# Will this change to a Trainium2 kernel pass its check?

The kernel runs 3 model parts in a row (ditl, santa, persimmon) on the 8 cores of one Trainium2 chip. It is written with Tile and Bass and kept as a source tree under src/, which a build step joins into one file. The check builds it, runs it in the instruction-level simulator with the race detector on, and compares the outputs with a reference. The source before the change passes.

## The change

~~~diff
--- a/src/ditl/layer.py
+++ b/src/ditl/layer.py
@@ -26,11 +26,12 @@
     env.nc.vector.memset(m.v[:], 1.0)
     landing = [getattr(m, f"{n}{g}")[:] for n in ("z", "xs", "mixes", "h2p", "ffp") for g in range(2)]
     with env.tc.collective(replica_groups=ALL, shared_outs=landing, sems=10) as cc:
-        attention_half(env, cc)
-        feed_forward_half(env, cc, load_next, load_keys)
-def attention_half(env, cc):
+        attention_half(env, cc, load_next)
+        feed_forward_half(env, cc, load_keys)
+def attention_half(env, cc, load_next):
     nc, m = env.nc, env.ditl
     pack = start(env)
+    load_next(env)
     c = consts.build(env)
     mod.silu(env, m)
     ln.first(env, m)
@@ -60,12 +61,11 @@
         exchange.scatter(cc, 4 + g, mixes[:], mix[:], "R p (S i) -> S p R i")
     env.stream.behind(m.mix0)
     weights.down(env, (2,))
-def feed_forward_half(env, cc, load_next, load_keys):
+def feed_forward_half(env, cc, load_keys):
     m, stream = env.ditl, env.stream
-    out.first(env, m)
+    out.first(env, m, lambda s: fold.gains(env, env.santa, s))
     stream.behind(m.mix1)
     santa_weights.projections(env)
-    load_next(env)
     out.second(env, m)
     weights.down(env, (3,), paced=True)
     load_keys(env, (1,), 2)
--- a/src/ditl/out.py
+++ b/src/ditl/out.py
@@ -36,7 +36,7 @@
     residual(env, m, s, g, x1, both(m, "xl")[g], m.gate0, PIECES[i], bank, count)
     norm.stats(env.nc, s, x1[:, PIECES[i]], work(m, g), i)
     s.free(s.dve, m.work, *env.arena.banks(BANKS[g][i]))
-def first(env, m):
+def first(env, m, meanwhile):
     nc = env.nc
     with section(env, "a_out0", 0) as s:
         for i in range(2):
@@ -47,8 +47,9 @@
         nc.scalar.preload_act_table(ACT.Gelu_apprx_tanh)
     with section(env, "a_columns1", 2) as s:
         mod.columns(env, m, s)
+        meanwhile(s)
     with section(env, "a_level0", 1) as s:
-        fill = iter((4, 0, 1, 1, 1))
+        fill = iter((1, 0, 1, 1, 1))
         level(env, m, s, 0, lambda: [warm.one(env, 7) for _ in range(next(fill))])
         s.free(s.pe, env.consts.ones, env.consts.blocks, *env.arena.banks(7))
 def level(env, m, s, g, idle=lambda: None):
--- a/src/santa/fold.py
+++ b/src/santa/fold.py
@@ -6,17 +6,27 @@
 def load(env, m):
     nc = env.nc
     for i, name in enumerate(("santa_g_a", "santa_b_a")):
-        for a in range(2):
-            nc.sync.dma_start(out=m.ga[:, i, a].rearrange("p (h k) -> p h k", h=2), in_=env.ins[name][1024 * a : 1024 * a + 1024].rearrange("(h p k) -> p h k", p=128, k=4))
+        nc.sync.dma_start(out=m.grow[32 * i : 32 * i + 1, :], in_=env.ins[name][:].unsqueeze(0))
     pack = columns.Pack(m.rows)
     for name in ("b_q", "b_k", "b_v", "b_up", "g_m", "b_m"):
         pack.load(nc.sync, name, env.ins["santa_" + name])
     return pack
+def gains(env, m, s):
+    nc = env.nc
+    for i in range(2):
+        ps = env.arena.bank(5 + i)
+        for tile in range(16):
+            first = 512 * (tile // 4) + tile % 4
+            last = nc.tensor.matmul(ps[:, tile : tile + 1], m.grow[32 * i : 32 * i + 1, first : first + 509 : 4], env.consts.ones[32 * i : 32 * i + 1, 0:1], start=True, stop=True)
+    nc.vector.wait_ge(s.pe.sem, s.pe.up(last))
+    for i in range(2):
+        for dst in (m.ga, m.ga32):
+            s.dve.up(nc.vector.tensor_copy(dst[:, i].rearrange("p a k -> p (a k)"), env.arena.bank(5 + i)[:, 0:16]))
+    s.free(s.pe, m.grow, env.consts.ones)
+    s.free(s.dve, m.ga, m.ga32, *env.arena.banks(5, 6))
 def weights(env, m):
     nc, wkv, wq = env.nc, env.stream.get("b_kv"), env.stream.get("b_q")
     with section(env, "b_fold", 1) as s:
-        s.dve.up(nc.vector.tensor_copy(m.ga32[:], m.ga[:]))
-        nc.vector.wait_ge(s.dve.sem, s.dve.n)
         for k in range(8):
             for i, (w1, w2, view) in enumerate((
                 (wq[:, 0, k, :], wq[:, 1, k, :], lambda t: t),
@@ -25,7 +35,7 @@
                 n = s.dve.up(nc.vector.tensor_scalar_mul(view(m.fold[:, i, :]), w2, m.ga32[:, 0, 1, k : k + 1]))
                 nc.vector.wait_ge(s.dve.sem, n)
                 s.dve.up(nc.vector.scalar_tensor_tensor(out=view(m.wf[:, k, 256 * i : 256 * i + 256]), in0=w1, scalar=m.ga32[:, 0, 0, k : k + 1], in1=view(m.fold[:, i, :]), op0=MUL, op1=ADD))
-        s.free(s.dve, m.ga, m.ga32, m.fold, m.wf, wkv, wq)
+        s.free(s.dve, m.ga32, m.fold, m.wf, wkv, wq)
 def bias(env, m):
     nc, wkv, wq, ps = env.nc, env.stream.get("b_kv"), env.stream.get("b_q"), env.arena.bank(6)
     with section(env, "b_bias", 0) as s:
--- a/src/santa/layer.py
+++ b/src/santa/layer.py
@@ -80,6 +80,7 @@
             give(cc, 0, m, 0, i)
         env.stream.behind(*(getattr(m, f"po0{n}") for n in range(4)))
         weights.down(env, range(1, 4))
+        warm.up(env, 8, 7, 0)
         ffn.up_first(env, m, env.b_up)
         env.stream.pause()
         out.sums(env, m, 0, 0, x, 0)
--- a/src/santa/plan.py
+++ b/src/santa/plan.py
@@ -4,6 +4,7 @@
 SLOTS = [A + (100 + 8 * i) * KB for i in range(12)]
 TABLE = {
     "wf": ([128, 8, 512], BF16, A + 44 * KB),
+    "grow": ([64, 2048], BF16, A + 96 * KB),
     "ga": ([128, 2, 2, 8], BF16, A + 58 * KB + 512),
     "ga32": ([128, 2, 2, 8], F32, A + 58 * KB + 576),
     "fold": ([128, 2, 256], F32, A + 59 * KB),
~~~

## Review

This look is to find how src/santa/plan.py places ga, ga32 and their neighbours in bytes, and what A is.

~~~text
$ cat -n src/santa/plan.py | sed -n '1,80p'
1	from src.common.types import BF16, F32, KB
2	A = 4 * KB
3	T = A + 196 * KB
4	SLOTS = [A + (100 + 8 * i) * KB for i in range(12)]
5	TABLE = {
6	    "wf": ([128, 8, 512], BF16, A + 44 * KB),
7	    "ga": ([128, 2, 2, 8], BF16, A + 58 * KB + 512),
8	    "ga32": ([128, 2, 2, 8], F32, A + 58 * KB + 576),
9	    "fold": ([128, 2, 256], F32, A + 59 * KB),
10	    "rows": ([44, 128], BF16, A + 43 * KB),
11	    "cols": ([128, 44], F32, T + 6688),
12	    "bias": ([128, 4], F32, T + 6880),
13	    "work": ([128, 64], F32, A + 8 * KB),
14	    "brow": ([128, 1024], BF16, A),
15	    **{f"xn{g}": ([128, 512], BF16, A + (6 + g) * KB) for g in range(2)},
16	    **{f"xt{g}": ([128, 8, 48], BF16, A + 40 * KB + 768 * g) for g in range(2)},
17	    "xs0": ([128, 8, 8, 48], BF16, A + 12 * KB),
18	    "xs1": ([128, 8, 8, 48], BF16, A + 18 * KB),
19	    "kv": ([128, 2, 96], BF16, A + 42 * KB),
20	    "kvs": ([128, 8, 2, 96], BF16, A + 64 * KB),
21	    "q": ([128, 2, 768], BF16, A + 28 * KB),
22	    "kt": ([128, 768], BF16, A + 31 * KB),
23	    "vt": ([128, 768], BF16, A + 32 * KB + 512),
24	    "v": ([128, 6, 128], BF16, A + 34 * KB),
25	    "p": ([128, 3, 768], BF16, A + 18 * KB),
26	    "pt": ([128, 2, 768], BF16, A + 24 * KB),
27	    "mixq": ([128, 2, 128], BF16, A + 67 * KB),
28	    "nm": ([128, 12], F32, A + 67 * KB + 512),
29	    "sums": ([128, 12], F32, A + 67 * KB + 576),
30	    "rec": ([128, 12], F32, A + 67 * KB + 640),
31	    "mix0": ([128, 2, 384], BF16, A + 3 * KB + 512),
32	    "mix1": ([128, 2, 384], BF16, A + 2 * KB),
33	    **{f"po1{i}": ([128, 3, 512], BF16, SLOTS[5 + i // 2] + i % 2 * 3 * KB) for i in range(4)},
34	    **{f"po0{i}": ([128, 3, 512], BF16, A + (18, 21, 28, 31)[i] * KB) for i in range(4)},
35	    **{f"zo{g}{i}": ([128, 3, 512], BF16, SLOTS[10 - 2 * g + i // 2] + i % 2 * 3 * KB) for g in range(2) for i in range(4)},
36	    "x11": ([128, 1024], F32, A + 12 * KB),
37	    "x10": ([128, 1024], F32, A + 16 * KB),
38	    "xn21": ([128, 1024], BF16, A + 36 * KB),
39	    "xn20": ([128, 1024], BF16, A + 2 * KB),
40	    "h21a": ([128, 10, 48], BF16, A + 24 * KB),
41	    "h21b": ([128, 6, 48], BF16, A + 24 * KB + 960),
42	    "h20": ([128, 16, 48], BF16, A + 25 * KB + 512),
43	    "h2s1a": ([128, 8, 10, 48], BF16, A + 40 * KB),
44	    "h2s1b": ([128, 8, 6, 48], BF16, A + 47 * KB + 512),
45	    "h2s0": ([128, 8, 16, 48], BF16, A + 52 * KB),
46	    **{f"hid{g}{i}": ([128, 2, 384], BF16, A + (28 + 6 * g) * KB + 1536 * i) for g in range(2) for i in range(4)},
47	    **{f"part1{i}": ([128, 3, 512], BF16, (A + 20 * KB, SLOTS[11], SLOTS[11] + 3 * KB)[i]) for i in range(3)},
48	    **{f"part0{i}": ([128, 3, 512], BF16, A + (52 + 3 * i) * KB) for i in range(3)},
49	    **{f"z{i}": ([128, 3, 512], BF16, A + (64 + 3 * i) * KB) for i in range(4)},
50	    **{f"{n}{ab}": ([128, 2 - i, 512], BF16, A + (at + 2 * i) * KB) for n, at in (("part03", 61), ("z3", 73)) for i, ab in enumerate("ab")},
51	    "ya": ([128, 512], BF16, A + 5 * KB),
52	    "yb": ([128, 512], BF16, A + 6 * KB),
53	    **{f"yo{i}": ([128, 512], BF16, A + (24 + i) * KB) for i in range(4)},
54	}
~~~

src/santa/plan.py gives ga at A + 58 KB + 512 and ga32 64 bytes above it; the added grow row covers A + 96 KB to A + 100 KB (2048 BF16), just under SLOTS[0]. This look is to find what surrounds the changed calls in the ditl layer.

~~~text
$ cat -n src/ditl/layer.py | sed -n '1,80p'
1	from src.common import bias, columns, consts, exchange, tokens, warm
2	from src.common.types import ACT, ALL
3	from src.ditl import attention, ffn, ln, mod, out, plan, qkv, weights
4	from src.santa import fold
5	from src.santa import weights as santa_weights
6	def start(env):
7	    nc, m = env.nc, env.ditl
8	    nc.scalar.preload_act_table(ACT.Tanh)
9	    runs = tokens.own_rows(env.ins["ditl_x"], env.pid)
10	    for i, eng in ((2, nc.scalar), (0, nc.sync), (1, nc.scalar), (3, nc.sync)):
11	        p, n, rows = runs[i]
12	        eng.dma_start(out=m.x[p : p + n, :], in_=rows)
13	        if i == 2:
14	            mod.load(env, m)
15	    weights.mod(env, 0)
16	    qkv.load(env, m)
17	    weights.qkv(env)
18	    mod.load_first(env, m)
19	    pack = columns.Pack(m.rows)
20	    for name in ("b_mod", "b_up"):
21	        pack.load(nc.sync, name, env.ins["ditl_" + name])
22	    bias.load(nc.sync, m.brow, [env.ins[name][:] for name in ("ditl_b_o", "ditl_b_down")])
23	    return pack
24	def run(env, load_next, load_keys):
25	    m = env.ditl = env.arena.table("a", plan.TABLE)
26	    env.nc.vector.memset(m.v[:], 1.0)
27	    landing = [getattr(m, f"{n}{g}")[:] for n in ("z", "xs", "mixes", "h2p", "ffp") for g in range(2)]
28	    with env.tc.collective(replica_groups=ALL, shared_outs=landing, sems=10) as cc:
29	        attention_half(env, cc)
30	        feed_forward_half(env, cc, load_next, load_keys)
31	def attention_half(env, cc):
32	    nc, m = env.nc, env.ditl
33	    pack = start(env)
34	    c = consts.build(env)
35	    mod.silu(env, m)
36	    ln.first(env, m)
37	    exchange.gather(cc, 0, m.z0[:], m.part0[:], "R i f -> S R (i f)")
38	    for g, xs in enumerate((m.xs0, m.xs1)):
39	        exchange.gather(cc, 1 + g, xs[:], m.xt[:, g], "R p k i -> S p R k i")
40	    consts.build_rest(env)
41	    ln.split(env, m)
42	    qkv.prepare(env, m)
43	    qkv.fold(env, m, 1)
44	    pack.turn(nc, env.arena.bank(7), c.ident)
45	    pack.out(nc, m.bmod[:], "b_mod", "b_up")
46	    consts.build_sums(env)
47	    warm.up(env, 14, 5)
48	    qkv.first(env, m)
49	    attention.early(env, m)
50	    qkv.second(env, m)
51	    env.stream.behind(m.xt)
52	    weights.mod(env, 1)
53	    weights.out(env)
54	    weights.up(env, range(4))
55	    weights.down(env, (0, 1))
56	    mod.second(env, m)
57	    exchange.gather(cc, 3, m.z1[:], m.part1[:], "R i f -> S R (i f)")
58	    attention.run(env, m)
59	    for g, (mix, mixes) in enumerate(((m.mix0, m.mixes0), (m.mix1, m.mixes1))):
60	        exchange.scatter(cc, 4 + g, mixes[:], mix[:], "R p (S i) -> S p R i")
61	    env.stream.behind(m.mix0)
62	    weights.down(env, (2,))
63	def feed_forward_half(env, cc, load_next, load_keys):
64	    m, stream = env.ditl, env.stream
65	    out.first(env, m)
66	    stream.behind(m.mix1)
67	    santa_weights.projections(env)
68	    load_next(env)
69	    out.second(env, m)
70	    weights.down(env, (3,), paced=True)
71	    load_keys(env, (1,), 2)
72	    exchange.to_partner(env, cc, 6, m.h2p0[:], m.h20[:])
73	    ffn.up(env, m, 0, 0, (0, 1), 0, {12: lambda s: out.level(env, m, s, 1)})
74	    ffn.up(env, m, 1, 0, (4, 6), 1, {8: lambda s: ln.turn(env, m, s, 1)})
75	    exchange.to_partner(env, cc, 7, m.h2p1[:], m.h21[:])
76	    fold.weights(env, env.santa)
77	    ffn.up(env, m, 0, 1, (7, 5), 2)
78	    ffn.up(env, m, 1, 1, (0, 1), 0)
79	    santa_weights.up(env, range(4), paced=True)
80	    ffn.down_partner(env, m)
~~~

The same plan lines leave open who else lies at A + 96 KB while the ditl layer runs. This look is to find the ditl placements, and which of them touch A + 58 KB or A + 96 KB.

~~~text
$ cat -n src/ditl/plan.py | sed -n '1,80p'
1	from src.common.types import BF16, F32, KB
2	A = 4 * KB
3	TABLE = {
4	    "x": ([128, 1024], BF16, A),
5	    "xn": ([128, 1024], BF16, A + 6 * KB),
6	    **{f"{n}{g}": ([128, 512], t, A + (at + size * g) * KB) for g in range(2) for n, t, at, size in (
7	        ("x1", F32, 2, 2), ("xn", BF16, 6, 1), ("y", BF16, 10, 1), ("ffp", BF16, 38, 1), ("xl", BF16, 70, 1), ("ffs", BF16, 78, 1), ("tmp", F32, 80, 2))},
8	    **{f"gate{i}": ([128, 512], F32, A + (68 + 4 * i) * KB) for i in range(2)},
9	    "work": ([128, 64], F32, A + 8 * KB),
10	    "own": ([128, 32], F32, A + 8 * KB + 256),
11	    "cond": ([1, 128], BF16, A + 40 * KB),
12	    "th": ([1, 128], F32, A + 41 * KB),
13	    "srow": ([1, 128], BF16, A + 42 * KB),
14	    "sc": ([128, 1], BF16, A + 8 * KB + 448),
15	    "cols": ([128, 48], F32, A + 8 * KB + 480),
16	    "bmod": ([128, 64], F32, A + 8 * KB + 672),
17	    "rows": ([64, 128], BF16, A + 9 * KB + 32),
18	    "part0": ([16, 128], BF16, A + 9 * KB + 288),
19	    "part1": ([32, 128], BF16, A + 9 * KB + 544),
20	    "pt": ([128, 2, 8, 512], BF16, A + 12 * KB),
21	    "xs0": ([128, 8, 8, 64], BF16, A + 12 * KB),
22	    "xs1": ([128, 8, 8, 64], BF16, A + 20 * KB),
23	    **{f"hid{i}": ([128, 8, 128], BF16, A + (28 + 2 * i) * KB) for i in range(4)},
24	    "wf": ([128, 3, 8, 128], BF16, A + 28 * KB),
25	    "xt": ([128, 2, 8, 64], BF16, A + 34 * KB),
26	    "sh": ([128, 8], BF16, A + 36 * KB),
27	    "bm1": ([128, 2, 8], BF16, A + 36 * KB + 32),
28	    "qkb": ([128, 2], F32, A + 36 * KB + 64),
29	    "b3": ([1, 3, 128], BF16, A + 36 * KB + 128),
30	    "vrow": ([1, 128], BF16, A + 36 * KB + 896),
31	    "brow": ([128, 1024], BF16, A + 76 * KB),
32	    "q": ([128, 2, 2, 8, 64], BF16, A + 44 * KB),
33	    "k": ([128, 2, 2, 8, 64], BF16, A + 48 * KB),
34	    "v": ([128, 8, 2, 65], BF16, A + 52 * KB),
35	    "mw": ([128, 4, 128], BF16, A + 54 * KB + 256),
36	    "mixq": ([128, 8, 128], BF16, A + 55 * KB + 256),
37	    "rec": ([128, 4, 4], F32, A + 57 * KB + 256),
38	    "mx": ([128, 2, 4], F32, A + 57 * KB + 320),
39	    "mix0": ([128, 512], BF16, A + 58 * KB),
40	    "mix1": ([128, 512], BF16, A + 59 * KB),
41	    **{f"mixes{g}": ([128, 8, 64], BF16, A + (60 + g) * KB) for g in range(2)},
42	    **{f"h2{p}{g}": ([128, 8, 64], BF16, A + (62 + 2 * i + g) * KB) for i, p in enumerate(("", "p")) for g in range(2)},
43	    "z0": ([8, 2048], BF16, A + 84 * KB),
44	    "z1": ([8, 4096], BF16, A + 88 * KB),
45	}
~~~

src/ditl/plan.py ends at z1, A + 88 KB with 4096 BF16, so at A + 96 KB; no ditl tensor of the table lies at A + 96 KB to A + 100 KB. mix0 of ditl covers A + 58 KB to A + 59 KB, over ga and ga32. The plan lines do not show how sections and banks run in the ditl output code. This look is to find the banks that out.first and level use, and where the new gains call stands between them.

~~~text
$ cat -n src/ditl/out.py | sed -n '1,80p'
1	from src.common import bias, norm, warm
2	from src.common.section import section
3	from src.common.types import ACT, ADD, MUL
4	from src.ditl import config as cfg
5	from src.ditl import ln, mod
6	PIECES = (slice(0, 256), slice(256, 512))
7	BANKS = ((0, 1), (6, 5))
8	def both(m, name):
9	    return [getattr(m, f"{name}{g}") for g in range(2)]
10	def work(m, g):
11	    return m.work[:, 32 * g : 32 * g + 32]
12	def start(env, m, bank, row, cols):
13	    for h in range(2):
14	        part = slice(512 * h + cols.start, 512 * h + cols.stop)
15	        bias.start(env.nc, bank[64 * h : 64 * h + 64], env.consts.ones, m.brow, row, part, skip_group_check=True)
16	def product(env, m, s, g, i):
17	    nc, cols, bank = env.nc, PIECES[i], env.arena.bank(BANKS[g][i])[:, 0:256]
18	    ws, mixes = [env.stream.get(f"a_o{j}") for j in range(2)], (m.mixes0, m.mixes1)[g]
19	    start(env, m, bank, 0, cols)
20	    for r in range(8):
21	        for h in range(2):
22	            w = ws[r // 4][:, r % 4, 512 * h + cols.start : 512 * h + cols.stop]
23	            last = nc.tensor.matmul(bank[64 * h : 64 * h + 64], mixes[:, r], w, start=False, stop=r == 7, skip_group_check=True)
24	    n = s.pe.up(last)
25	    s.free(s.pe, *ws, mixes, m.brow, env.consts.ones)
26	    return bank, n
27	def residual(env, m, s, g, out, x, gate, cols, bank, count):
28	    nc, tmp = env.nc, both(m, "tmp")[g]
29	    nc.vector.wait_ge(s.pe.sem, count)
30	    for dst, a, b, op in ((tmp, bank, gate[:, cols], MUL), (out, tmp[:, cols], x[:, cols], ADD)):
31	        n = s.dve.up(nc.vector.tensor_tensor(out=dst[:, cols], in0=a, in1=b, op=op))
32	        nc.vector.wait_ge(s.dve.sem, n)
33	    s.free(s.dve, tmp, x, out, gate)
34	def add(env, m, s, g, i, bank, count):
35	    x1 = both(m, "x1")[g]
36	    residual(env, m, s, g, x1, both(m, "xl")[g], m.gate0, PIECES[i], bank, count)
37	    norm.stats(env.nc, s, x1[:, PIECES[i]], work(m, g), i)
38	    s.free(s.dve, m.work, *env.arena.banks(BANKS[g][i]))
39	def first(env, m):
40	    nc = env.nc
41	    with section(env, "a_out0", 0) as s:
42	        for i in range(2):
43	            add(env, m, s, 0, i, *product(env, m, s, 0, i))
44	        norm.aggregate(nc, s, work(m, 0), 2)
45	        s.free(s.dve, m.work)
46	        mod.gate(env, m, s, 1, 4, nc.scalar)
47	        nc.scalar.preload_act_table(ACT.Gelu_apprx_tanh)
48	    with section(env, "a_columns1", 2) as s:
49	        mod.columns(env, m, s)
50	    with section(env, "a_level0", 1) as s:
51	        fill = iter((4, 0, 1, 1, 1))
52	        level(env, m, s, 0, lambda: [warm.one(env, 7) for _ in range(next(fill))])
53	        s.free(s.pe, env.consts.ones, env.consts.blocks, *env.arena.banks(7))
54	def level(env, m, s, g, idle=lambda: None):
55	    c, x1, xn, power = env.consts, both(m, "x1")[g], both(m, "xn")[g], (env.consts.power1, env.consts.power5)[g]
56	    norm.level(env.nc, s, xn[:], [x1[:]], work(m, g), 2, cfg.EPS, c.minus_half, power, c.pairs32, env.arena.bank(3), idle)
57	    s.free(s.pe, c.pairs32)
58	    s.free(s.dve, x1, xn, m.work, power, *env.arena.banks(3))
59	    s.free(s.pool, power, c.minus_half)
60	def second(env, m):
61	    with section(env, "a_out1", 2) as s:
62	        counts = [product(env, m, s, 1, 0)]
63	        ln.turn(env, m, s, 0)
64	        counts.append(product(env, m, s, 1, 1))
65	        for i in range(2):
66	            add(env, m, s, 1, i, *counts[i])
67	        norm.aggregate(env.nc, s, work(m, 1), 2)
68	        s.free(s.dve, m.work)
~~~

Hazards: mix0 overlap, banks 5 and 6 against BANKS[1], engine order, and grow rows. This look asks what s.free does.

~~~text
$ cat -n src/common/section.py | sed -n '1,26p'
1	from contextlib import contextmanager
2	ENGINES = ("pe", "act", "dve", "pool", "sp")
3	class Count:
4	    def __init__(self, sem):
5	        self.sem, self.n = sem, 0
6	    def up(self, inst, by=1):
7	        inst.then_inc(self.sem, by)
8	        self.n += by
9	        return self.n
10	class Section:
11	    def __init__(self, sems, done):
12	        self.done = done
13	        for name, sem in zip(ENGINES, sems):
14	            setattr(self, name, Count(sem))
15	    def free(self, count, *tensors, at=None):
16	        self.done.setdefault((count.sem, count.n if at is None else at), []).extend(t[:] for t in tensors)
17	@contextmanager
18	def section(env, name, which=0):
19	    done = {}
20	    s = Section(env.sems[which], done)
21	    with env.tc.tile_critical(name=name, done=done):
22	        yield s
23	        for e in ENGINES:
24	            c = getattr(s, e)
25	            if c.n:
26	                done.setdefault((c.sem, c.n), [])
~~~

src/common/section.py lines 19 to 26 hand frees to tile_critical with a dictionary of semaphore counts; each section starts its counts from 0. The section file left open how tile_critical finds accesses. This look asks which docs pages describe it.

~~~text
$ grep -rnE tile_critical docs
(library or docs, not printed)
~~~

The docs hits include docs/trainium-docs/programming-models/02-tile.md lines 118 to 140. This look asks what a critical section with done waits for.

~~~text
$ cat -n docs/trainium-docs/programming-models/02-tile.md | sed -n '114,185p'
(library or docs, not printed)
~~~

For sections with done=, 02-tile.md lines 137 to 180 say that a body instruction is held by Tile until preceding work on its operands is done, that at the edges of a body it orders tensors placed by alloc_sbuf_tensor_at on shared bytes under different names like one tensor, that order inside a body is left to the kernel, and that listed values have to be true. Signals and handshakes have exceptions there. This look asks what load_next in the santa layer loads, and who turns its rows.

~~~text
$ cat -n src/santa/layer.py | sed -n '1,80p'
1	from src.common import exchange, warm
2	from src.common.section import section
3	from src.common.types import ACT, ALL
4	from src.ditl import layer as ditl
5	from src.persimmon import layer as persimmon
6	from src.persimmon import weights as persimmon_weights
7	from src.santa import attention, ffn, fold, ln, out, plan, qkv, weights
8	def load(env):
9	    env.santa = env.arena.table("b", plan.TABLE)
10	    env.pack_b = fold.load(env, env.santa)
11	def early(env):
12	    nc, m = env.nc, env.santa
13	    env.pack_b.turn(nc, env.arena.bank(3), env.consts.ident)
14	    fold.bias(env, m)
15	def give(cc, slot, m, g, i):
16	    nb = out.ORDER[i]
17	    zs = [getattr(m, f"zo{g}{n}")[:] for n in out.ORDER[i - 1 : i + 1]] if i % 2 else None
18	    exchange.scatter(cc, slot + i // 2, getattr(m, f"zo{g}{nb}")[:], getattr(m, f"po{g}{nb}")[:], "R (S i) t f -> S (R i) t f", i=16, wait=i % 2 == 1, acquire=zs)
19	def attention_half(env):
20	    tc, m, x, c = env.tc, env.santa, (env.ditl.y0, env.ditl.y1), env.consts
21	    landing = [m.xs0[:], m.xs1[:], m.kvs[:], env.y0_all[:, :, :, :]] + [getattr(m, f"zo1{n}")[:] for n in range(4)]
22	    with tc.collective(replica_groups=ALL, shared_outs=landing, sems=7) as cc:
23	        later, earlier = ln.First(env, m, 1, c.power2), ln.First(env, m, 0, c.power0)
24	        work = lambda g: out.work(m, g)
25	        ditl.down(env, 1, 2, work)
26	        ditl.down(env, 0, 0, work, {(0, 9): later.level, (1, 15): later.turn})
27	        exchange.gather(cc, 0, m.xs1[:], m.xt1[:], "R p k i -> S p R k i")
28	        with section(env, "b_level0", 1) as s:
29	            fill = iter((4,))
30	            earlier.level(s, lambda: [warm.one(env, 4) for _ in range(next(fill, 0))])
31	            s.free(s.pe, c.ones, c.blocks, *env.arena.banks(4))
32	        early(env)
33	        with section(env, "b_turn0", 1) as s:
34	            earlier.turn(s)
35	            env.nc.scalar.preload_act_table(ACT.Exp)
36	        env.pack_b.out(env.nc, m.cols[:], "b_q", "b_m")
37	        fold.bias_out(env, m)
38	        qkv.keys_values(env, m)
39	        exchange.gather(cc, 1, m.kvs[:], m.kv[:], "R p k t -> S p R k t")
40	        exchange.settle(env, m.kv)
41	        exchange.gather(cc, 2, m.xs0[:], m.xt0[:], "R p k i -> S p R k i")
42	        ditl.finish(env, cc, (5, 6))
43	        out.load(env, m)
44	        persimmon.load(env)
45	        env.stream.behind(m.xt0, m.kv)
46	        weights.out(env)
47	        persimmon_weights.keys(env, (0, 2))
48	        qkv.later(env, m)
49	        qkv.order(env, m)
50	        attention.run(env, m, out.Products(env, m, 1, (1, 3, 5)))
51	        persimmon.turn_keys(env, range(4, 8), 1, (0, 1, 2, 3))
52	        for i in range(4):
53	            give(cc, 3, m, 1, i)
54	        env.stream.behind(*(getattr(m, f"po1{n}") for n in range(4)))
55	        weights.down(env, (0,))
56	    at = {name: env.pack_b.at[name][0] for name in env.pack_b.at}
57	    env.b_up, gains = at["b_up"], (at["g_m"], at["b_m"])
58	    landing = [getattr(m, f"zo0{n}")[:] for n in range(4)] + [m.h2s1a[:], m.h2s1b[:], m.h2s0[:]]
59	    with tc.collective(replica_groups=ALL, shared_outs=landing, sems=6) as cc:
60	        rest, one, two = out.Products(env, m, 0, (6, 7)), ln.Second(env, m, 1, c.power3), ln.Second(env, m, 0, c.power4)
61	        out.sums(env, m, 1, 0, x, 1)
62	        with section(env, "b_ln2", 0) as s:
63	            out.add(env, m, s, 1, 1, x)
64	            one.spread(s)
65	            turns = iter((2, 2, 2, 0))
66	            one.level(s, lambda: rest.run(s, next(turns), dve=False))
67	            env.nc.tensor.wait_ge(s.dve.sem, s.dve.n)
68	            one.turn(s, gains)
69	            s.free(s.dve, *env.arena.banks(0))
70	            s.free(s.act, m.cols, *env.arena.banks(2))
71	            rest.free_own(s)
72	        exchange.gather(cc, 2, m.h2s1a[:], m.h21a[:], "R p k i -> S p R k i")
73	        exchange.settle(env, m.h21a)
74	        exchange.gather(cc, 5, m.h2s1b[:], m.h21b[:], "R p k i -> S p R k i")
75	        out.products(env, rest, 6, 1, (4, 5, 6, 7))
76	        persimmon.coefficients(env)
77	        persimmon.turn_keys(env, (*range(4), *range(8, 12)), 0, (0, 1, 2, 3))
78	        out.add_bias(env, m, 1, 6, hold_pool=True)
79	        for i in range(4):
80	            give(cc, 0, m, 0, i)
~~~

santa load fills rows at A + 43 KB and grow. This look asks where the weight stream places its pieces, in particular against A + 43 KB and A + 96 KB.

~~~text
$ cat -n src/common/stream.py | sed -n '1,43p'
1	from src.common.types import BF16, KB
2	SLOT = 8 * KB
3	SLOTS = 12
4	RING = 104 * KB
5	CACHE = 80 * KB
6	class Stream:
7	    def __init__(self, env):
8	        self.env, self.loads = env, {}
9	        self.sems = [env.tc.alloc_semaphore(f"slot{i}") for i in range(SLOTS + 3)]
10	        self.gate, self.held = env.tc.alloc_semaphore("gate"), 0
11	        self.paused = env.tc.alloc_semaphore("paused")
12	    def behind(self, *sources):
13	        sp = self.env.nc.sync
14	        with self.env.tc.tile_critical(name="behind", done={(self.paused, 1): [t[:] for t in sources]}):
15	            sp.clobber_nop([sp.lower_ap(t[:]) for t in sources])
16	            sp.nop().then_inc(self.paused, 1)
17	    def sent(self, source):
18	        self.held += 1
19	        self.behind(source)
20	    def pause(self):
21	        self.held += 1
22	        with self.env.tc.tile_critical(name="pause", done={(self.paused, 1): []}):
23	            self.env.nc.sync.wait_ge(self.gate, self.held)
24	            self.env.nc.sync.nop().then_inc(self.paused, 1)
25	    def close(self):
26	        self.behind(*{t.name: t for t in self.loads.values()}.values())
27	    def go(self, engine):
28	        engine.nop().then_inc(self.gate, 1)
29	    def load(self, name, shape, srcs, slot, paced=False):
30	        at = RING + slot * SLOT if slot < SLOTS else CACHE + (slot - SLOTS) * SLOT
31	        t = self.env.arena.place(f"w_{name}", shape, BF16, at)
32	        parts, done, sem = srcs(t), {}, self.sems[slot]
33	        with self.env.tc.tile_critical(name=f"load_{name}", done=done):
34	            for view, src in parts:
35	                if paced:
36	                    self.held += 1
37	                    self.env.nc.sync.wait_ge(self.gate, self.held)
38	                self.env.nc.sync.dma_start(out=view, in_=src).then_inc(sem, 16)
39	            done[(sem, 16 * len(parts))] = [t[:]]
40	        self.loads[name] = t
41	        return t
42	    def get(self, name):
43	        return self.loads[name]
~~~

src/common/stream.py lines 2, 3, 5 and 30 place slot 14 at 80 + 2 x 8 = 96 KB to 104 KB, and grow is at 4 + 96 = 100 KB to 104 KB, so slot 14 shares its bytes. In gains, the sixteen matmuls of rows 0 precede those of rows 32. This look asks which docs lines say whether matmuls in different PE row tiles can finish out of order.

~~~text
$ grep -rnE 'row tile|row-tile|row group|row tiles' docs
(library or docs, not printed)
~~~

The hits say that small-K matmuls with operands sliced onto distinct row groups can run at the same time, and they advise a separate PSUM bank for each row tile. This look asks who in persimmon loads through the stream and into which slot.

~~~text
$ grep -rnE 'slot|stream\.|SLOT|KEYS|KB' src/persimmon
src/persimmon/proj.py:5:    wq, wk, wv = (env.stream.get(f"c_w{n}") for n in "qkv")
src/persimmon/layer.py:25:def share(env, cc, slot, slot2):
src/persimmon/layer.py:27:    exchange.scatter(cc, slot, m.hp[:], m.h[:].rearrange("p k t -> p (k t)"), "R (S i) f -> S (R i) f", i=16)
src/persimmon/layer.py:28:    exchange.gather(cc, slot2, m.hs[:].rearrange("p k t -> p (k t)"), m.hp[112:128, :], "R i f -> S (R i) f")
src/persimmon/layer.py:29:def share_rows(env, cc, slot):
src/persimmon/layer.py:31:    exchange.from_core_7(env, cc, slot, m.xr[:], lambda r: ys[r // 2 % 2][64 * (r // 4) : 64 * (r // 4) + 48, (r % 2) * 256 : (r % 2 + 1) * 256])
src/persimmon/layer.py:71:def mix(env, cc, slot):
src/persimmon/layer.py:72:    exchange.gather(cc, slot, env.persimmon.mixes[:], env.persimmon.mix[:], "R p k t -> S p R k t")
src/persimmon/layer.py:73:def output(env, slot):
src/persimmon/layer.py:76:    return slot, [m.ys[:, r, :] for r in range(8)], m.y[:], m.ys[:]
src/persimmon/values.py:22:    nc, o, v = env.nc, env.arena.bank(1), env.stream.get(f"c_v{j}")
src/persimmon/plan.py:1:from src.common.types import BF16, F32, KB
src/persimmon/plan.py:2:A = 4 * KB
src/persimmon/plan.py:3:T = A + 196 * KB
src/persimmon/plan.py:5:    "xn": ([128, 1024], BF16, A + 34 * KB),
src/persimmon/plan.py:6:    "h": ([128, 16, 48], BF16, A + 38 * KB),
src/persimmon/plan.py:7:    "hs": ([128, 16, 48], BF16, A + 40 * KB),
src/persimmon/plan.py:8:    "hp": ([128, 768], BF16, A + 41 * KB + 512),
src/persimmon/plan.py:11:    "qd": ([48, 4, 2, 64], BF16, A + 3 * KB),
src/persimmon/plan.py:12:    "v": ([48, 4, 64], BF16, A + 39 * KB + 512),
src/persimmon/plan.py:13:    "rot": ([48, 2, 4, 64], F32, A + 26 * KB),
src/persimmon/plan.py:14:    "t2": ([48, 2, 4, 64], F32, A + 10 * KB),
src/persimmon/plan.py:15:    "sel": ([128, 192, 8], F32, A + 40 * KB),
src/persimmon/plan.py:16:    "px": ([128, 24, 9, 8], BF16, A + 46 * KB),
src/persimmon/plan.py:17:    "rec": ([128, 192], F32, A + 50 * KB),
src/persimmon/plan.py:18:    "u": ([128, 192], BF16, A + 51 * KB),
src/persimmon/plan.py:19:    "vp": ([64, 192], F32, A + 34 * KB),
src/persimmon/plan.py:20:    "mixes": ([128, 8, 2, 48], BF16, A + 36 * KB + 512),
src/persimmon/plan.py:21:    "ys": ([48, 8, 256], BF16, A + 20 * KB),
src/persimmon/plan.py:30:    "e9": ([128, 24, 9], F32, A + 34 * KB + 768),
src/persimmon/plan.py:31:    "small": ([128, 4, 32], F32, A + 35 * KB + 608),
src/persimmon/plan.py:32:    "mix": ([128, 2, 48], BF16, A + 9 * KB + 256),
src/persimmon/plan.py:33:    "gb": ([128, 2, 16], BF16, A + 9 * KB + 448),
src/persimmon/plan.py:34:    "gains": ([48, 2, 64], BF16, A + 9 * KB + 512),
src/persimmon/plan.py:35:    "angle": ([48, 2, 16], BF16, A + 9 * KB + 768),
src/persimmon/plan.py:37:    "sf": ([48, 2, 32], F32, A + 8 * KB + 512),
src/persimmon/plan.py:38:    "work": ([128, 32], F32, A + 8 * KB + 768),
src/persimmon/plan.py:40:    "ss": ([48, 24], F32, A + 9 * KB),
src/persimmon/weights.py:5:        env.stream.load(f"c_k{j}", [128, 8, 512], lambda t: [(t[:, g : g + n], w[:, 8 * j + g : 8 * j + g + n, :]) for g in range(0, 8, n)], 12 + j, paced > 0)
src/persimmon/weights.py:9:        env.stream.load(f"c_v{j}", [128, 8, 512], lambda t, j=j: [(t[:], w[:, 8 * j : 8 * j + 8, :])], slot=(8, 0, 1)[j])
(45 lines in all)
~~~

src/persimmon/weights.py line 5 puts key piece j in slot 12 + j, so c_k2 shares bytes with grow; src/santa/layer.py line 47 loads it after ditl's halves on SP. c_k2 follows the listed free of grow. The doubt on completion order across row tiles remains. This look asks which lines of the tensor engine page treat row tiles.

~~~text
$ grep -rnE '⚠️.*(tile|order)|race detector|program order' docs/trainium-docs/engines/01-tensor-engine.md
(library or docs, not printed)
~~~

docs/trainium-docs/engines/01-tensor-engine.md line 406 records, for matmuls of different length on different tiles and from timing alone, that one increment on the last matmul waited for all of them.

## Verdict

1. The change loads the gains as two rows in grow, turns them on PE in a_columns1 into banks 5 and 6, and copies them to ga and ga32; DMAs and the b_fold copy did this before.
2. Values: 512 * (tile // 4) + tile % 4 with stride 4 equals the old (a h p k) layout.
3. Bytes: ga and ga32 lie inside ditl mix0 (A + 58 KB). Its send precedes a_columns1, and for tensors that alloc_sbuf_tensor_at placed on shared bytes under different names Tile orders the accesses at the edges of a section with done=. grow is 100 to 104 KB; ditl z1 ends at 100 KB. Slot 14 (96 to 104 KB) takes c_k2, loaded later on SP (santa/layer.py 47), with grow listed as free. rows at A + 43 KB meets no ditl placement.
4. Banks: gains lists 5 and 6 after its copies, before a_out1 uses them.
5. b_fold gets Tile's wait for ga32.
6. The fill iterator keeps five entries.
7. The heaviest risk is one increment covering matmuls in row tiles 0 and 32. They use separate banks, and the tensor engine page, line 406, reports from timing alone, for matmuls of different length on different tiles, that such an increment waited for all of them. The simulator's own rule was not read; this stays slightly open, likely harmless.

Forecast: passes.

## The check

~~~text
tile_stack_ditl_santa_persimmon.py: 50 modules, 2241 lines
Relative error of output 0 in the simulator: 2.437e-03
Relative error of output 1 in the simulator: 4.868e-03
Relative error of output 2 in the simulator: 5.099e-03
1 passed
~~~

## What the pass rests on

The check passed with relative errors up to 5.099e-03, so the answer was right. The DVE wait in gains joins the PE matmuls of both row tiles to the copies out of banks 5 and 6. The question is whether the kernel fails when that wait alone is taken away.

In gains, src/santa/fold.py, DVE waits until PE has added its increment on the last of the 32 matmuls, and then copies banks 5 and 6 into ga and ga32. Tile adds no wait between instructions of one section body, so this wait alone orders the writes and the reads. The patch keeps the PE increment and drops the wait. Of the waits for PE written in this section, DVE then has just the earlier one of mod.columns, for PE count 1, and likely reads bank 5 while PE still writes it. The race detector should report an unordered access of PE and DVE to a PSUM bank.

~~~diff
--- a/src/santa/fold.py
+++ b/src/santa/fold.py
@@ -18,7 +18,7 @@
         for tile in range(16):
             first = 512 * (tile // 4) + tile % 4
             last = nc.tensor.matmul(ps[:, tile : tile + 1], m.grow[32 * i : 32 * i + 1, first : first + 509 : 4], env.consts.ones[32 * i : 32 * i + 1, 0:1], start=True, stop=True)
-    nc.vector.wait_ge(s.pe.sem, s.pe.up(last))
+    s.pe.up(last)
     for i in range(2):
         for dst in (m.ga, m.ga32):
             s.dve.up(nc.vector.tensor_copy(dst[:, i].rearrange("p a k -> p (a k)"), env.arena.bank(5 + i)[:, 0:16]))
~~~

Data race: the race detector should name PE matmuls and DVE tensor_copy instructions of gains in section a_columns1, on PSUM bank 5 or 6, during the run and not at the build.

~~~text
tile_stack_ditl_santa_persimmon.py: 50 modules, 2241 lines
E   concourse.bass_interp.WorkerRaceCondition: Worker process crashed during simulation: 1 (exit code 1), 3 (exit code 1), 4 (exit code 1), 6 (exit code 1), 7 (exit code 1), 8 (exit code 1)
E   Worker 1 raised bass_rust.PsumBankConflict: PSUM bank conflict (core 0): DVE READ(bank5) and the earlier PE WRITE(bank5) both use PSUM bank 5, partitions 0-31, and nothing orders them: the earlier instruction is PE instruction #576 and engine DVE is only synchronized with PE instructions through #560. Two engines may not access one 2048-byte PSUM bank within the same 32-partition quadrant at the same time, reads included and whether or not their bytes overlap (here partitions 0-127 on PE and 0-127 on DVE): the bank is one single-ported RAM per partition and the hardware does not arbitrate. On trn2 the NEFF runs to completion and NRT reports TRAINIUM_NC_ERROR_TYPE_PSUM_COLLISION (NRT_EXEC_COMPLETED_WITH_ERR, code 1004), a colliding read can return corrupted data and a colliding Activation or DVE write is mostly dropped; measured for every pairing of a PE write, an Activation read or write and a DVE read or write in one block, clean across quadrants and across banks. Order the two with a semaphore wait, or put them on different banks. (neuron-cc's scheduler fences such pairs, in a 
E   Prior Instruction I-1384 :  PE Matmult out=[dt.float32@bank5_set+15:[[512, 128], [1, 1]]] in=[dt.bfloat16@timed_kernel/const_ones_290_set:[[128, 1], [1, 1]], dt.bfloat16@timed_kernel/b_grow_192_set+1539:[[2048, 1], [4, 128]]] start_tensor_calc=True stop_tensor_calc=True tile_size=(32, 128) tile_position=(0, 0)  layer=timed_kernel
E   Current Instruction I-1401 : DVE TensorCopy wait:S[DMAHOSTGEN1_88]>=32 out=[dt.bfloat16@timed_kernel/b_ga_193_set:[[32, 128], [1, 16]]] in=[dt.float32@bank5_set:[[512, 128], [1, 16]]]  update:S[dve2]++1 layer=timed_kernel
E   Prior WRITE AP: PhysicalAccessPattern(ap=[[512, 128], [1, 1]], offset=15, dtype=dt.float32, dynamic_ap_info=None, memref='bank5', memsetref='bank5_set', shape_register=None, bass_ap=None)
E   Current READ AP: PhysicalAccessPattern(ap=[[512, 128], [1, 16]], offset=0, dtype=dt.float32, dynamic_ap_info=None, memref='bank5', memsetref='bank5_set', shape_register=None, bass_ap=None)
E   Prior Instruction Traceback:
E     File "test_sim_stack_ditl_santa_persimmon.py", line 1161, in test_tile_stack_ditl_santa_persimmon
E       _rtest()
E     File "test_sim_stack_ditl_santa_persimmon.py", line 867, in test_tile_stack_ditl_santa_persimmon
E       _ret = tile_stack_ditl_santa_persimmon_kernel(tc, ins, outs)
E     File "src/main.py:25, in tile_stack_ditl_santa_persimmon_kernel
E       schedule__run(env)
E     File "src/schedule.py:5, in schedule__run
E       ditl_layer__run(env, santa_layer__load, persimmon_weights__keys)
E     File "src/ditl/layer.py:30, in ditl_layer__run
E       ditl_layer__feed_forward_half(env, cc, load_keys)
E     File "src/ditl/layer.py:66, in ditl_layer__feed_forward_half
E       ditl_out__first(env, m, lambda s: santa_fold__gains(env, env.santa, s))
E     File "src/ditl/out.py:50, in ditl_out__first
E       meanwhile(s)
E     File "src/ditl/layer.py:66, in <lambda>
E       ditl_out__first(env, m, lambda s: santa_fold__gains(env, env.santa, s))
E     File "src/santa/fold.py:20, in santa_fold__gains
E       last = nc.tensor.matmul(ps[:, tile : tile + 1], m.grow[32 * i : 32 * i + 1, first : first + 509 : 4], env.consts.ones[32 * i : 32 * i + 1, 0:1], start=True, stop=True)
E   Current Instruction Traceback:
E     File "test_sim_stack_ditl_santa_persimmon.py", line 1161, in test_tile_stack_ditl_santa_persimmon
E       _rtest()
E     File "test_sim_stack_ditl_santa_persimmon.py", line 867, in test_tile_stack_ditl_santa_persimmon
E       _ret = tile_stack_ditl_santa_persimmon_kernel(tc, ins, outs)
E     File "src/main.py:25, in tile_stack_ditl_santa_persimmon_kernel
E       schedule__run(env)
E     File "src/schedule.py:5, in schedule__run
E       ditl_layer__run(env, santa_layer__load, persimmon_weights__keys)
E     File "src/ditl/layer.py:30, in ditl_layer__run
E       ditl_layer__feed_forward_half(env, cc, load_keys)
E     File "src/ditl/layer.py:66, in ditl_layer__feed_forward_half
E       ditl_out__first(env, m, lambda s: santa_fold__gains(env, env.santa, s))
E     File "src/ditl/out.py:50, in ditl_out__first
E       meanwhile(s)
...
E       ditl_out__first(env, m, lambda s: santa_fold__gains(env, env.santa, s))
E     File "src/santa/fold.py:24, in santa_fold__gains
E       s.dve.up(nc.vector.tensor_copy(dst[:, i].rearrange("p a k -> p (a k)"), env.arena.bank(5 + i)[:, 0:16]))
E   (The other workers' errors are in this exception's `raised`, and on stderr.)
1 failed
~~~

## Why

In src/santa/fold.py, gains writes banks 5 and 6 with 32 PE matmuls, raises the PE count on the last, and makes DVE wait for that count before copying the banks into ga and ga32. The changed kernel passed. With the wait removed and the increment kept, the run failed with PsumBankConflict on bank 5: a DVE copy into ga read it, while DVE was synchronized with PE through #560 and the write was #576. The runs do not isolate the placement of grow, the reuse of mix0's bytes by ga and ga32, the frees, or the added warm.up. Product and residual in src/ditl/out.py, before and after the change, and the passing gains held with DVE waiting for the PE count of the last matmul before reading the bank; gains without that wait failed.

Read before the verdict: src/santa/plan.py:1-80, src/ditl/layer.py:1-80, src/ditl/plan.py:1-80, src/ditl/out.py:1-80, src/common/section.py:1-26, docs/trainium-docs/programming-models/02-tile.md:114-185, src/santa/layer.py:1-80, src/common/stream.py:1-43.
